# Will this change to a Trainium2 kernel pass its check?

The kernel runs 3 model parts in a row (falcon, hunyuan, whisper) on the 8 cores of one Trainium2 chip. It is written with Tile and Bass and kept as a source tree under src/, which a build step joins into one file. The check builds it, runs it in the instruction-level simulator with the race detector on, and compares the outputs with a reference. The source before the change passes.

## The change

~~~diff
--- a/src/common/ffn.py
+++ b/src/common/ffn.py
@@ -30,10 +30,10 @@
         self.env, self.weight, self.mh, self.bias = env, weight, mh, bias
         self.send_at, self.recv_at, self.n = send_at, recv_at, 0
     def run(self, pieces, m0, count, rows, close, banks, sum_banks, stream=None):
-        env, t, i, n = self.env, rows.stop - rows.start, self.n % len(self.send_at), 0
+        env, t, n = self.env, rows.stop - rows.start, 0
+        send = env.tile("send", [128, 8, count, t], BF, self.send_at[self.n % len(self.send_at)])
+        recv = env.tile("recv", [128, 8, count, t], BF, self.recv_at[self.n % len(self.recv_at)])
         self.n += 1
-        send = env.tile("send", [128, 8, count, t], BF, self.send_at[i])
-        recv = env.tile("recv", [128, 8, count, t], BF, self.recv_at[i])
         for j in range(count):
             c = slice(128 * (m0 + j), 128 * (m0 + j) + 128)
             for hid, place, view in pieces:
--- a/src/common/stream.py
+++ b/src/common/stream.py
@@ -40,10 +40,20 @@
             self.queue.pop(0)
             tile = self.env.tile(load.name, load.shape, BF, at)
             for dst, src in load.parts:
-                self.env.nc.sync.dma_start(out=dst(tile), in_=src)
+                self.load(dst(tile), src)
             self.live.append((load.name, at, load.bytes))
             self.tiles[load.name] = tile
             self.at = at + load.bytes
+    def load(self, tile, src):
+        self.env.nc.sync.dma_start(out=tile, in_=src)
+    def side(self, load, at):
+        tile = self.env.tile(load.name, load.shape, BF, at)
+        for dst, src in load.parts:
+            self.load(dst(tile), src)
+        self.tiles[load.name] = tile
+    def hold(self, *aps):
+        sp = self.env.nc.sync
+        sp.keepalive_nop([sp.lower_ap(ap) for ap in aps])
     def take(self, name):
         assert name in self.tiles, f"{name} has no room yet; ring holds {[e[0] for e in self.live]}"
         return self.tiles[name]
--- a/src/common/vectors.py
+++ b/src/common/vectors.py
@@ -10,7 +10,7 @@
         nc.vector.memset(raw[:], 0.0)
     at, views = 0, {}
     for (key, v, w), n in zip(entries, counts):
-        nc.scalar.dma_start(out=raw[at:at + n, 0:w], in_=v[:].rearrange("(k p) -> k p", p=w))
+        env.stream.load(raw[at:at + n, 0:w], v[:].rearrange("(k p) -> k p", p=w))
         views[key] = out[:, at:at + n]
         at += n
     turned = env.bank(name + "_ps", [128, total], BF, bank)
@@ -20,12 +20,19 @@
 def row(env, name, v, span):
     n = v.shape[0]
     t = env.tile(name, [1, n], BF, span)
-    env.nc.scalar.dma_start(out=t[:], in_=v[:].unsqueeze(0))
+    env.stream.load(t[:], v[:].unsqueeze(0))
+    return t
+def rows_of(env, name, vs, span):
+    t = env.tile(name, [1, sum(v.shape[0] for v in vs)], BF, span)
+    at = 0
+    for v in vs:
+        env.stream.load(t[:, at:at + v.shape[0]], v[:].unsqueeze(0))
+        at += v.shape[0]
     return t
 def spread(env, name, v, p, span):
     n = v.shape[0]
     t = env.tile(name, [p, n], BF, span)
-    env.nc.scalar.dma_start(out=t[:], in_=v[:].unsqueeze(0).broadcast_to([p, n]))
+    env.stream.load(t[:], v[:].unsqueeze(0).broadcast_to([p, n]))
     return t
 def add_row(env, ps, bias, rows, start=True, stop=False):
     env.nc.tensor.matmul(ps, env.consts.ones[0:1, 0:rows], bias, start=start, stop=stop)
--- a/src/falcon/alibi.py
+++ b/src/falcon/alibi.py
@@ -3,7 +3,7 @@
 def constant_rows(env, plan, temp):
     nc, g = env.nc, env.nc.gpsimd
     slope = env.tile("f_slope", [HEADS, 1], BF, temp)
-    nc.scalar.dma_start(out=slope[:], in_=env.ins["falcon_slope"][:].unsqueeze(1))
+    env.stream.load(slope[:], env.ins["falcon_slope"][:].unsqueeze(1))
     pos = env.tile("f_pos", [HEADS, T], F32, temp)
     g.iota(pos[:], pattern=[[1, T]], base=0, channel_multiplier=0, allow_small_or_imprecise_dtypes=True)
     slope_f = env.tile("f_slope_f", [HEADS, 1], F32, temp)
--- a/src/falcon/ffn.py
+++ b/src/falcon/ffn.py
@@ -4,7 +4,7 @@
 from src.falcon.config import KD, MH, NEXT_M, PIECE
 FIRST = ((0, 3), (3, 3), (6, 3), (9, 2))
 LATER = ((NEXT_M, 3), (NEXT_M + 3, 2))
-SLOT = 3 * OWN2 * 8 * 2
+SLOT, SENDS, RECVS = 3 * OWN2 * 8 * 2, 4, 3
 def up(env, cols, h, hid, banks):
     def weight(k, m):
         return env.stream.take(f"f_wup{k // 4 * 4}")[:, k % 4, 128 * m:128 * m + 128]
--- a/src/falcon/plan.py
+++ b/src/falcon/plan.py
@@ -15,8 +15,8 @@
     return up + [rows(f"f_wdn{m}", ins["falcon_w_down"], 128 * m, 2) for m in range(0, MH, 2)]
 class Plan:
     def __init__(self, env, work):
-        self.small = work.sub(14 * 1024, "falcon small")
-        self.att = work.sub(24 * 1024, "falcon att")
+        self.small = work.sub(10 * 1024, "falcon small")
+        self.att = work.sub(25088, "falcon att")
         self.rest = work.sub(work.left, "falcon rest")
         att = self.att.again()
         self.q = env.tile("f_q", [128, HEADS, T], BF, att)
--- a/src/falcon/stages.py
+++ b/src/falcon/stages.py
@@ -40,12 +40,18 @@
                     env.stream.pump()
             qkv.project(env, plan, cols, bv, h, 128 * i0, 128 * n, (2, 3, 4, 5, 6))
         env.stream.done(*[f"f_w{w}{part}" for part in range(2) for w in "qkv"])
-    def attention(self):
-        env, plan = self.env, self.plan
+    def attention(self, before_mix):
+        env, plan, ins = self.env, self.plan, self.env.ins
         span = plan.rest.again()
         self.all_mix = env.tile("f_all_mix", [128, 2, 8, 128], BF, span)
         mixes = [env.tile("f_mix", [128, 8, 128], BF, span) for _ in range(2)]
         top, att = RowMax(env, plan, span), Attend(env, plan, span)
+        self.own = env.tile("f_own", [128, D], BF, span)
+        mix.fetch_own(env, ins["falcon_x"], self.own)
+        self.gain, self.bias = spread(env, "f_gm", ins["falcon_g_m"], 128, span), spread(env, "f_bm", ins["falcon_b_m"], 128, span)
+        self.b_o = row(env, "f_bo", ins["falcon_b_o"], plan.small)
+        self.b_down = row(env, "f_bdn", ins["falcon_b_down"], plan.small)
+        before_mix(span)
         top.run(0, (0, 1, 2), 7)
         for head in range(HEADS):
             pair = head // 2
@@ -57,16 +63,12 @@
             if head % 2:
                 att.turn(rows, mixes[pair][:], 7)
                 env.exchange.all_to_all(self.all_mix[:, pair, :, :], mixes[pair][:])
+        env.stream.hold(self.all_mix[:, 1, :, :])
     def output(self):
-        env, ins, plan = self.env, self.env.ins, self.plan
-        late = plan.att.again()
-        b_o = row(env, "f_bo", ins["falcon_b_o"], plan.small)
-        own = env.tile("f_own", [128, D], BF, late)
-        g, b = spread(env, "f_gm", ins["falcon_g_m"], 128, late), spread(env, "f_bm", ins["falcon_b_m"], 128, late)
+        env, plan = self.env, self.plan
         self.x1 = env.tile("f_x1", [128, D], F32, plan.att.end - D * 4)
-        mix.fetch_own(env, ins["falcon_x"], own)
-        self.norm = Norm2(env, own, self.x1, g, b, plan.small, late)
-        mix.project(env, self.all_mix, b_o, self.norm, (0, 1, 2, 3))
+        self.norm = Norm2(env, self.own, self.x1, self.gain, self.bias, plan.small, plan.rest.end - D * 2)
+        mix.project(env, self.all_mix, self.b_o, self.norm, (0, 1, 2, 3))
         self.norm.finish()
     def send(self):
         env = self.env
@@ -78,6 +80,8 @@
         self.alls = [env.tile("f_h2all", [128, 8, KD, PIECE], BF, span) for _ in range(4)]
         for q in range(4):
             self.norm.send(q, self.alls[q], span, 4 + q % 2)
+            if q % 2 == 0:
+                env.stream.hold(self.alls[q][:])
     def up(self):
         env = self.env
         for h, hid in zip(self.alls, (self.hid_x[:, :, 0:256], self.hid_x[:, :, 256:512], self.hid_y, self.hid_b)):
@@ -85,18 +89,18 @@
         env.stream.done(*[f"f_wup{k}" for k in range(0, KD, 4)])
     def down_first(self, hand_over):
         env = self.env
-        b_down = row(env, "f_bdn", env.ins["falcon_b_down"], self.plan.small)
         self.y = env.tile("f_y", [128, D], BF, hand_over)
-        at = [self.slots.take(ffn.SLOT) for _ in range(4)]
-        self.down = ffn.Down(env, b_down, self.x1, self.y, self.hid_x, self.hid_y, self.hid_b, at[0:2], at[2:4])
+        at = [self.slots.take(ffn.SLOT) for _ in range(ffn.SENDS + ffn.RECVS)]
+        self.down = ffn.Down(env, self.b_down, self.x1, self.y, self.hid_x, self.hid_y, self.hid_b, at[:ffn.SENDS], at[ffn.SENDS:])
         self.down.first((0, 1, 2, 3, 4), (5, 6))
     def down_later(self, banks, sum_banks, stream):
         env = self.env
         self.down.later(banks, sum_banks, stream)
         env.stream.done(*[f"f_wdn{m}" for m in range(0, MH, 2)])
-        every = env.nc.dram_tensor("falcon_every", [8, 128, D], BF, addr_space="Shared")
-        env.exchange.gather(every[:, :, :], self.y[:], "R p f -> S R p f", stream)
+        self.every = env.nc.dram_tensor("falcon_every", [8, 128, D], BF, addr_space="Shared")
+        env.exchange.gather(self.every[:, :, :], self.y[:], "R p f -> S R p f", stream)
+    def store(self):
         for block in BLOCKS:
-            dst, src = rows_in_order(every, *block, D)(env.outs[0])
-            env.nc.sync.dma_start(out=dst, in_=src)
+            dst, src = rows_in_order(self.every, *block, D)(self.env.outs[0])
+            self.env.nc.sync.dma_start(out=dst, in_=src)
 
--- a/src/hunyuan/config.py
+++ b/src/hunyuan/config.py
@@ -10,7 +10,7 @@
 SCALE = 0.106600358
 ROOT = float(E) ** 0.5
 N4 = D // 4
-CHUNKS = ((0, 4), (4, 4), (8, 3))
+CHUNKS = ((0, 3), (3, 3), (6, 3), (9, 2))
 K_AUG = 98
 V_W = E + 2
 
--- a/src/hunyuan/cross_kv.py
+++ b/src/hunyuan/cross_kv.py
@@ -1,15 +1,14 @@
 from src.common.norms import head_norm
 from src.common.turn import turn_all
 from src.common.types import BF, F32
-from src.common.vectors import add_row
+from src.common.vectors import add_row, rows_of
 from src.hunyuan.config import E, EPS, KM, MEM, MEM_D, MINE, V_W
-def run(env, gain, k_all, v_all, temp, banks):
-    nc, ins = env.nc, env.ins
+def inputs(env, temp):
     mem = env.tile("h_mem", [128, 2, MEM_D], BF, temp)
-    nc.scalar.dma_start(out=mem[:], in_=ins["hunyuan_mem"][:, :].rearrange("(j p) c -> p j c", p=128))
-    bias = env.tile("h_bckv", [1, 2 * MINE * E], BF, temp)
-    for i, n in enumerate(("ck", "cv")):
-        nc.scalar.dma_start(out=bias[:, MINE * E * i:MINE * E * (i + 1)], in_=ins[f"hunyuan_b_{n}"][:].unsqueeze(0))
+    env.stream.load(mem[:], env.ins["hunyuan_mem"][:, :].rearrange("(j p) c -> p j c", p=128))
+    return mem, rows_of(env, "h_bckv", [env.ins["hunyuan_b_ck"], env.ins["hunyuan_b_cv"]], temp)
+def run(env, mem, bias, gain, k_all, v_all, temp, banks):
+    nc = env.nc
     mem_t = env.tile("h_mem_t", [128, 2, KM, 128], BF, temp)
     k_mine = env.tile("h_k_mine", [E, MINE, MEM], BF, temp)
     v_mine = env.tile("h_v_mine", [128, 2, MINE, V_W], BF, temp)
@@ -26,7 +25,6 @@
         head_norm(env, kn[:], [ps[:, 0:MINE * E]], MINE, E, EPS, part, "h_ck")
         env.evac.copy(v_mine[:, j, :, 0:E], ps[:, MINE * E:].rearrange("p (h e) -> p h e", h=MINE))
         turn_all(env, k_mine[:, :, 128 * j:128 * j + 128], kn[:].rearrange("p h e -> p (h e)"), 128, E, MINE, banks[:1], scale=gain)
-    env.stream.done("h_wckv")
-    env.exchange.gather(k_all[:].rearrange("p r h t -> p r (h t)"), k_mine[:].rearrange("p h t -> p (h t)"))
-    env.exchange.gather(v_all[:].rearrange("p r j h e -> p r (j h e)"), v_mine[:].rearrange("p j h e -> p (j h e)"))
+    env.exchange.gather(k_all[:].rearrange("p r h t -> p r (h t)"), k_mine[:].rearrange("p h t -> p (h t)"), stream="side")
+    env.exchange.gather(v_all[:].rearrange("p r j h e -> p r (j h e)"), v_mine[:].rearrange("p j h e -> p (j h e)"), stream="side")
 
--- a/src/hunyuan/ffn.py
+++ b/src/hunyuan/ffn.py
@@ -7,6 +7,8 @@
         self.env, self.name, self.n, self.x, self.gate, self.y, self.stream = env, name, n, x, gate, y, stream
     def gather(self, h_t, first, span):
         env = self.env
+        self.bytes = span.sub(9 * KD * self.n * 2 + 64)
+        span = self.bytes.again()
         mine = env.tile(self.name + "_mine", [128, KD, self.n], BF, span)
         self.h = env.tile(self.name + "_hall", [128, 8, KD, self.n], BF, span)
         env.nc.gpsimd.tensor_copy(mine[:], h_t[:, :, first:first + self.n])
@@ -23,8 +25,8 @@
             self.pieces.append((hid, lambda send, j, cores=cores: send[:, cores, j, :], lambda ps: ps.rearrange("p (r t) -> p r t", t=self.n)))
     def down(self, bias, chunks, span, banks, sum_banks):
         env, n = self.env, self.n
-        size = max(c for _, c in chunks) * n * 8 * 2
-        at = [span.take(size) for _ in range(4 if len(chunks) > 1 else 2)]
+        size, slots = max(c for _, c in chunks) * n * 8 * 2, self.bytes.again() if len(chunks) > 1 else span
+        at = [slots.take(size) for _ in range(4 if len(chunks) > 1 else 2)]
         half = len(at) // 2
         sums = ffn.Sums(env, lambda m, c: env.stream.take(f"h_wdn{m // 2 * 2}")[:, m % 2, c], MH, bias, at[:half], at[half:])
         temp = env.tile(self.name + "_yt", [n, 512], F32, span)
--- a/src/hunyuan/modulate.py
+++ b/src/hunyuan/modulate.py
@@ -1,17 +1,23 @@
 from src.common.types import ACTF, ALU, BF, F32
-from src.common.vectors import add_row, columns, row
+from src.common.vectors import add_row, row
 from src.hunyuan.config import D, KD, OWN
 WIDTH = 6 * D // 8
 PART = WIDTH // 3
-def compute(env, temp, banks):
-    nc, ins = env.nc, env.ins
-    cond = columns(env, "h_cond", [("c", ins["hunyuan_cond"][0, :], 128)], temp, temp, banks[0])["c"]
+def inputs(env, temp):
+    cond = env.tile("h_cond", [KD, 128], BF, temp)
+    env.stream.load(cond[:], env.ins["hunyuan_cond"][0, :].rearrange("(k p) -> k p", p=128))
+    return cond, row(env, "h_bmod", env.ins["hunyuan_b_mod"], temp)
+def compute(env, cond, bias, temp, banks):
+    nc = env.nc
+    ps = env.bank("h_cond_ps", [128, KD], BF, banks[0])
+    nc.tensor.transpose(ps[:], cond[:], env.consts.ident[0:KD, 0:KD])
+    c = env.tile("h_cond_col", [128, KD], F32, temp)
     th = env.tile("h_tanh", [128, KD], F32, temp)
     s = env.tile("h_silu", [128, KD], BF, temp)
-    nc.scalar.activation(th[:], cond, ACTF.Tanh, scale=0.5)
-    nc.vector.scalar_tensor_tensor(th[:], th[:], 1.0, cond, ALU.add, ALU.mult)
+    nc.vector.tensor_copy(c[:], ps[:])
+    nc.scalar.activation(th[:], c[:], ACTF.Tanh, scale=0.5)
+    nc.vector.scalar_tensor_tensor(th[:], th[:], 1.0, c[:], ALU.add, ALU.mult)
     nc.vector.tensor_scalar_mul(s[:], th[:], 0.5)
-    bias = row(env, "h_bmod", ins["hunyuan_b_mod"], temp)
     out = env.tile("h_mod_row", [1, WIDTH], F32, temp)
     w = env.stream.take("h_wmod")
     for n in range(3):
@@ -21,16 +27,15 @@
         for k in range(KD):
             nc.tensor.matmul(ps[:], s[:, k:k + 1], w[:, k, c], start=False, stop=k == KD - 1)
         env.evac.copy(out[:, c], ps[:])
-    env.stream.done("h_wmod")
     mine = nc.dram_tensor("h_mod_mine", [WIDTH], F32)
     every = nc.dram_tensor("h_mod_all", [6 * D], F32)
     nc.gpsimd.dma_start(out=mine[:].unsqueeze(0), in_=out[:])
-    env.exchange.gather(every[:], mine[:], "R e -> S (R e)")
+    env.exchange.gather(every[:], mine[:], "R e -> S (R e)", "side")
     return every
 def fetch(env, every, span, temp, bank):
     nc = env.nc
     raw = env.tile("h_mod_raw", [6 * KD, 128], F32, temp)
-    nc.scalar.dma_start(out=raw[:], in_=every[:].rearrange("(k p) -> k p", p=128))
+    nc.gpsimd.dma_start(out=raw[:], in_=every[:].rearrange("(k p) -> k p", p=128))
     cols = env.tile("h_mod_col", [128, 6 * KD], F32, span)
     ps = env.bank("h_mod_turn", [128, 6 * KD], F32, bank)
     nc.tensor.transpose(ps[:], raw[:], env.consts.ident32[0:6 * KD, 0:6 * KD])
@@ -40,7 +45,7 @@
     gates = []
     for j in (2, 5):
         g = env.tile(f"h_gate{j}", [OWN, D], F32, span)
-        nc.scalar.dma_start(out=g[:], in_=every[D * j:D * j + D].unsqueeze(0).broadcast_to([OWN, D]))
+        nc.gpsimd.dma_start(out=g[:], in_=every[D * j:D * j + D].unsqueeze(0).broadcast_to([OWN, D]))
         gates.append(g)
     part = {j: cols[:, KD * j:KD * j + KD] for j in range(6)}
     return part, gates
--- a/src/hunyuan/stages.py
+++ b/src/hunyuan/stages.py
@@ -3,41 +3,48 @@
 from src.common.owners import BLOCKS, MORE, NEXT, rows_in_order
 from src.common.turn import turn_all
 from src.common.types import ALU, BF, F32
-from src.common.vectors import add_row, columns, row
-from src.hunyuan import cross, cross_kv, modulate, qkv
+from src.common.vectors import add_row, columns, row, rows_of
+from src.hunyuan import cross, cross_kv, modulate, plan, qkv
 from src.hunyuan.config import CHUNKS, D, E, EPS, HEADS, K_AUG, KD, MEM, MH, MINE, N4, OWN, ROOT, SCALE, T, TILES, V_W
 from src.hunyuan.ffn import ALL_CHUNKS, Part
 from src.hunyuan.self_attn import SelfAttention
 class Hunyuan:
     def __init__(self, env, keep):
-        self.env, self.keep = env, keep
-        self.k_all = env.tile("h_k_all", [E, 8, MINE, MEM], BF, keep)
-        self.v_all = env.tile("h_v_all", [128, 8, 2, MINE, V_W], BF, keep)
+        self.env, self.small = env, keep.sub(1024)
+        self.keep = keep.sub(keep.left)
+    def fetch(self, temp):
+        env, ins = self.env, self.env.ins
+        w_mod, w_ckv = plan.loads_before(ins)
+        env.stream.side(w_ckv, temp)
+        self.text = cross_kv.inputs(env, temp)
+        self.cond = modulate.inputs(env, temp)
+        env.stream.side(w_mod, self.keep.start)
     def before(self, temp, banks):
-        env, ins = self.env, self.env.ins
+        env, ins, keep = self.env, self.env.ins, self.keep
         span = temp.again()
-        g = columns(env, "h_gain", [(n, ins[f"hunyuan_g_{n}"], E) for n in ("qn", "kn", "cqn", "ckn")], self.keep, span, banks[0])
+        g = columns(env, "h_gain", [(n, ins[f"hunyuan_g_{n}"], E) for n in ("qn", "kn", "cqn", "ckn")], self.small, span, banks[0])
         for n in g:
             env.nc.vector.tensor_scalar_mul(g[n], g[n], ROOT * (SCALE if "q" in n else 1.0))
         self.gain = {n: v[0:E, :] for n, v in g.items()}
-        self.b_up = columns(env, "h_bup", [("b", ins["hunyuan_b_up"], 128)], self.keep, span, banks[0])["b"]
-        every = modulate.compute(env, span, banks)
-        self.mod, self.gates = modulate.fetch(env, every, self.keep, span, banks[0])
-        cross_kv.run(env, self.gain["ckn"], self.k_all, self.v_all, temp.again(), banks)
+        self.b_up = columns(env, "h_bup", [("b", ins["hunyuan_b_up"], 128)], self.small, span, banks[0])["b"]
+        every = modulate.compute(env, *self.cond, span, banks)
+        self.k_all = env.tile("h_k_all", [E, 8, MINE, MEM], BF, keep)
+        self.v_all = env.tile("h_v_all", [128, 8, 2, MINE, V_W], BF, keep)
+        self.mod, self.gates = modulate.fetch(env, every, keep, span, banks[0])
+        cross_kv.run(env, *self.text, self.gain["ckn"], self.k_all, self.v_all, temp.again(), banks)
     def attention_input(self, x, temp, span):
-        env = self.env
+        env, ins = self.env, self.env.ins
         self.x = x
+        self.rows = rows_of(env, "h_bqkv", [ins[f"hunyuan_b_{n}"] for n in "qkv"], temp), row(env, "h_bo", ins["hunyuan_b_o"], temp)
         mine = env.tile("h_ht", [128, KD, OWN], BF, temp)
         self.h = env.tile("h_hall", [128, KD, T], BF, span)
         norm_turn(env, mine, x, EPS, self.mod[1], self.mod[0], temp, "h_n1", (6, 7))
         env.exchange.gather(self.h[:].rearrange("p k (r t) -> p k r t", t=OWN), mine[:], "R p k t -> S p k R t")
+        env.stream.hold(self.h[:])
     def attention(self, work):
         env, ins, nc, x, h = self.env, self.env.ins, self.env.nc, self.x, self.h
         span = work.again()
-        bias = env.tile("h_bqkv", [1, 3 * MINE * E], BF, span)
-        for i, n in enumerate("qkv"):
-            nc.scalar.dma_start(out=bias[:, MINE * E * i:MINE * E * (i + 1)], in_=ins[f"hunyuan_b_{n}"][:].unsqueeze(0))
-        b_o = row(env, "h_bo", ins["hunyuan_b_o"], span)
+        bias, b_o = self.rows
         q, k = (env.tile(n, [128, MINE, T], BF, span) for n in ("h_q", "h_k"))
         v = env.tile("h_v", [128, TILES, MINE, V_W], BF, span)
         nc.gpsimd.memset(q[64:128, :, :], 0.0)
@@ -97,7 +104,7 @@
         self.h_t = env.tile("h_h3t", [128, KD, OWN], BF, span)
         norm_turn(env, self.h_t, self.x1[:], EPS, self.mod[4], self.mod[3], temp, "h_n3", (6, 7))
         self.x_more = env.tile("h_x_more", [MORE, D], F32, span)
-        env.nc.scalar.dma_start(out=self.x_more[:], in_=self.x1[NEXT:OWN, :])
+        env.nc.gpsimd.dma_start(out=self.x_more[:], in_=self.x1[NEXT:OWN, :])
     def feed_forward(self, part, first, groups, chunks, span, banks, sum_banks):
         part.gather(self.h_t, first, span)
         part.up(self.b_up, groups, span, banks)
--- a/src/schedule.py
+++ b/src/schedule.py
@@ -5,7 +5,7 @@
 from src.common.exchange import Exchange
 from src.common.owners import NEXT
 from src.common.stream import Stream
-from src.common.types import BF
+from src.common.types import BF, ENG
 from src.falcon import plan as falcon_plan
 from src.falcon.stages import Falcon
 from src.hunyuan import plan as hunyuan_plan
@@ -17,7 +17,8 @@
 SBUF = 190 * 1024
 CONST, HAND, KEEP, RING = 2560, 4096, 27 * 1024, 62 * 1024
 def run(tc, ins, outs):
-    with tc.sbuf_pool(name="sbuf", bufs=1) as sbuf, tc.psum_pool(name="psum", bufs=1) as psum:
+    pools = tc.sbuf_pool(name="sbuf", bufs=1), tc.psum_pool(name="psum", bufs=1)
+    with pools[0] as sbuf, pools[1] as psum, tc.manual_schedule(engines={ENG.SP}):
         env = Env(tc, ins, outs, Arena(sbuf, psum))
         span = Span(0, SBUF, "sbuf")
         env.consts = Consts(env, span.sub(CONST, "constants"))
@@ -26,26 +27,26 @@
         hand_over = span.sub(HAND, "hand-over")
         keep = span.sub(KEEP, "what does not depend on the layer before")
         work = span.sub(span.left, "work")
-        env.stream.plan(falcon_plan.qkv_loads(ins) + falcon_plan.out_loads(ins) + hunyuan_plan.loads_before(ins))
+        env.stream.plan(falcon_plan.qkv_loads(ins) + falcon_plan.out_loads(ins))
         env.stream.plan(falcon_plan.ffn_loads(ins) + hunyuan_plan.loads(ins))
         env.stream.plan(whisper_plan.loads_before(ins) + whisper_plan.loads(ins))
         falcon, hunyuan = Falcon(env, work.again()), Hunyuan(env, keep)
         falcon.projections()
-        falcon.attention()
+        falcon.attention(hunyuan.fetch)
         falcon.output()
         falcon.send()
-        free = Span(falcon.plan.att.start, 12 * 1024)
-        hunyuan.before(free, (6, 7))
+        free = Span(falcon.plan.att.start, 16896)
+        hunyuan.before(free.again(), (6, 7))
         falcon.up()
         falcon.down_first(hand_over.again())
-        spare = Span(falcon.slots.at, work.end - falcon.slots.at)
-        hunyuan.attention_input(falcon.y[0:OWN, 0:D], free.again(), spare)
+        hunyuan.attention_input(falcon.y[0:OWN, 0:D], Span(work.end - 12 * 1024, 12 * 1024), free.again())
         falcon.down_later((0, 1, 2, 3), (4, 5), "late")
-        hunyuan.attention(Span(work.start, spare.start - work.start))
+        hunyuan.attention(Span(free.end, work.end - 12 * 1024 - free.end))
+        falcon.store()
         hunyuan.cross_attention()
-        hunyuan.norm3(hunyuan.work.again(), spare.again())
-        span = Span(work.start + 11 * 1024, spare.start - 17 * 1024 - work.start)
-        hunyuan.feed_next(env.tile("h_y_next", [NEXT, D], BF, hand_over.again()), spare.again(), (0, 1, 2), (3, 4, 5))
+        hunyuan.norm3(hunyuan.work.again(), free.again())
+        span = Span(hunyuan.work.start + 11 * 1024, hunyuan.work.end - hunyuan.work.start - 11 * 1024)
+        hunyuan.feed_next(env.tile("h_y_next", [NEXT, D], BF, hand_over.again()), free.again(), (0, 1, 2), (3, 4, 5))
         hunyuan.feed_more(span.again(), (0, 1, 2), (3, 4), "late")
         hunyuan.store("late")
         late = work.again()
--- a/src/whisper/cross_kv.py
+++ b/src/whisper/cross_kv.py
@@ -12,7 +12,7 @@
     w_ck, w_cv = env.stream.take("w_wck"), env.stream.take("w_wcv")
     for j in range(R_TILES):
         m = env.tile("w_mem", [128, D], BF, mem_at[j % 4])
-        nc.scalar.dma_start(out=m[:], in_=ins["whisper_mem"][128 * j:128 * j + 128, :])
+        env.stream.load(m[:], ins["whisper_mem"][128 * j:128 * j + 128, :])
         cols = slice(128 * j, 128 * j + 128)
         turn_all(env, mem_t[:, :, cols], m, 128, 128, KD, banks[0:2])
         ps = env.bank("w_cv_ps", [128, G], F32, banks[2 + j % 2])
--- a/src/whisper/stages.py
+++ b/src/whisper/stages.py
@@ -1,6 +1,6 @@
 from src.common.norms import norm_turn
 from src.common.types import BF, F32
-from src.common.vectors import columns, row
+from src.common.vectors import columns, row, rows_of
 from src.whisper import cross, cross_kv, ffn, self_attn, wide
 from src.whisper.config import D, E, EPS, G, HEADS, K_AUG, KD, MEM, R_TILES, SCALE, T, V_W
 class Whisper:
@@ -24,9 +24,7 @@
         x1, x2 = (env.tile(n, [T, D], F32, work) for n in ("w_x1", "w_x2"))
         span = work.sub(work.left)
         rest = span.again()
-        bias = env.tile("w_bqkv", [1, 3 * G], BF, rest)
-        for i, n in enumerate("qkv"):
-            nc.scalar.dma_start(out=bias[:, G * i:G * i + G], in_=ins[f"whisper_b_{n}"][:].unsqueeze(0))
+        bias = rows_of(env, "w_bqkv", [ins[f"whisper_b_{n}"] for n in "qkv"], rest)
         b_o, b_cq, b_co, b_up, b_down = (row(env, f"w_b{n}", ins[f"whisper_b_{n}"], rest) for n in ("o", "cq", "co", "up", "down"))
         q_t, k_t = (env.tile(n, [128, HEADS, T], BF, rest) for n in ("w_q", "w_k"))
         v = env.tile("w_v", [T, HEADS, V_W], BF, rest)
~~~

## Review

The change moves many loads onto the SP queue, puts SP under a manual schedule and relocates spans of memory. This look asks in which order src/falcon/stages.py places and uses its tiles before the change.

~~~text
$ cat -n src/falcon/stages.py | sed -n '1,80p'
1	from src.common.owners import BLOCKS, rows_in_order
2	from src.common.types import BF, F32
3	from src.common.vectors import columns, row, spread
4	from src.falcon import ffn, mix, qkv
5	from src.falcon.alibi import constant_rows
6	from src.falcon.attend import Attend
7	from src.falcon.config import D, E, HEADS, KD, MH, PIECE, T, TILES
8	from src.falcon.norm1 import Norm1
9	from src.falcon.norm2 import Norm2
10	from src.falcon.plan import Plan
11	from src.falcon.scores import RowMax
12	GROUPS = ((0, 1), (1, 1), (2, 2), (4, 2), (6, 2))
13	class Falcon:
14	    def __init__(self, env, work):
15	        self.env, self.plan = env, Plan(env, work)
16	    def projections(self):
17	        env, plan, ins = self.env, self.plan, self.env.ins
18	        span = plan.rest.again()
19	        n1 = Norm1(env, span)
20	        xs = [n1.fetch(i) for i in range(2)]
21	        env.stream.pump("f_wk1")
22	        xs.append(n1.fetch(2))
23	        env.stream.pump("f_wv1")
24	        xs += [n1.fetch(i) for i in range(3, 5)]
25	        cols = self.cols = columns(env, "f_vec", [
26	            ("g_a", ins["falcon_g_a"], 128), ("b_a", ins["falcon_b_a"], 128), ("b_q", ins["falcon_b_q"], 128),
27	            ("b_k", ins["falcon_b_k"], 128), ("b_up", ins["falcon_b_up"], 128)], plan.small, span, 7)
28	        cols["b_q8"] = env.tile("f_bq8", [128, 2], F32, plan.small)[:]
29	        env.nc.vector.tensor_scalar_mul(cols["b_q8"], cols["b_q"], qkv.SCALE)
30	        bv = row(env, "f_bv", ins["falcon_b_v"], plan.small)
31	        constant_rows(env, plan, span.sub(10 * 1024 + 128))
32	        h_at = [span.take(KD * 256 * 2) for _ in range(2)]
33	        for g, (i0, n) in enumerate(GROUPS):
34	            h = env.tile("f_h", [128, KD, 128 * n], BF, h_at[g % 2])
35	            for i in range(i0, i0 + n):
36	                n1.run(i, xs[i], cols, h, 128 * (i - i0), (0, 1))
37	                if i + 5 < TILES:
38	                    xs.append(n1.fetch(i + 5))
39	                elif i + 5 == TILES:
40	                    env.stream.pump()
41	            qkv.project(env, plan, cols, bv, h, 128 * i0, 128 * n, (2, 3, 4, 5, 6))
42	        env.stream.done(*[f"f_w{w}{part}" for part in range(2) for w in "qkv"])
43	    def attention(self):
44	        env, plan = self.env, self.plan
45	        span = plan.rest.again()
46	        self.all_mix = env.tile("f_all_mix", [128, 2, 8, 128], BF, span)
47	        mixes = [env.tile("f_mix", [128, 8, 128], BF, span) for _ in range(2)]
48	        top, att = RowMax(env, plan, span), Attend(env, plan, span)
49	        top.run(0, (0, 1, 2), 7)
50	        for head in range(HEADS):
51	            pair = head // 2
52	            if head + 1 < HEADS:
53	                top.run(head + 1, (0, 1, 2), 7)
54	            if head % 2 == 0:
55	                rows = env.tile("f_rows", [128, TILES, 2 * E], BF, att.rows_at[pair])
56	            att.head(head, rows, (3, 4), (5, 6))
57	            if head % 2:
58	                att.turn(rows, mixes[pair][:], 7)
59	                env.exchange.all_to_all(self.all_mix[:, pair, :, :], mixes[pair][:])
60	    def output(self):
61	        env, ins, plan = self.env, self.env.ins, self.plan
62	        late = plan.att.again()
63	        b_o = row(env, "f_bo", ins["falcon_b_o"], plan.small)
64	        own = env.tile("f_own", [128, D], BF, late)
65	        g, b = spread(env, "f_gm", ins["falcon_g_m"], 128, late), spread(env, "f_bm", ins["falcon_b_m"], 128, late)
66	        self.x1 = env.tile("f_x1", [128, D], F32, plan.att.end - D * 4)
67	        mix.fetch_own(env, ins["falcon_x"], own)
68	        self.norm = Norm2(env, own, self.x1, g, b, plan.small, late)
69	        mix.project(env, self.all_mix, b_o, self.norm, (0, 1, 2, 3))
70	        self.norm.finish()
71	    def send(self):
72	        env = self.env
73	        span = self.plan.rest.again()
74	        self.hid_x = env.tile("f_hidx", [128, MH, 512], BF, span)
75	        self.hid_y = env.tile("f_hidy", [128, MH, 256], BF, span)
76	        self.hid_b = env.tile("f_hidb", [128, MH, 256], BF, span)
77	        self.slots = span.again_from()
78	        self.alls = [env.tile("f_h2all", [128, 8, KD, PIECE], BF, span) for _ in range(4)]
79	        for q in range(4):
80	            self.norm.send(q, self.alls[q], span, 4 + q % 2)
~~~

The memory hazard on norm2 is open, as its late span becomes an integer address. This look asks which tiles src/falcon/norm2.py takes from that argument.

~~~text
$ cat -n src/falcon/norm2.py | sed -n '1,75p'
1	from src.common.norms import inv_sqrt
2	from src.common.turn import turn_rows
3	from src.common.types import ALU, BF, F32
4	from src.falcon.config import D, EPS, KD, PIECE
5	class Norm2:
6	    def __init__(self, env, own, x1, gain, bias, small, span):
7	        self.env, self.own, self.x1, self.gain, self.bias, self.small = env, own, x1, gain, bias, small
8	        self.stats = env.tile("f_n2_st", [128, 4, 6], F32, small)
9	        self.mv = env.tile("f_n2_mv", [128, 2], F32, small)
10	        self.inv = env.tile("f_n2_inv", [128, 1], F32, small)
11	        self.h = env.tile("f_h2", [128, D], BF, span)
12	    def take(self, n, ps):
13	        nc, c = self.env.nc, slice(512 * n, 512 * n + 512)
14	        nc.vector.tensor_tensor(self.x1[:, c], ps, self.own[:, c], ALU.add)
15	        nc.vector.bn_stats(self.stats[:, n, :], self.x1[:, c])
16	    def finish(self):
17	        env, nc = self.env, self.env.nc
18	        nc.vector.bn_aggr(self.mv[:], self.stats[:])
19	        inv_sqrt(env, self.inv[:], self.mv[:, 1:2], EPS, self.small, "f_n2")
20	        for n in range(4):
21	            c = slice(512 * n, 512 * n + 512)
22	            nc.vector.tensor_scalar(self.h[:, c], self.x1[:, c], self.mv[:, 0:1], self.inv[:], ALU.subtract, ALU.mult)
23	            nc.vector.tensor_tensor(self.h[:, c], self.h[:, c], self.gain[:, c], ALU.mult)
24	            nc.vector.tensor_tensor(self.h[:, c], self.h[:, c], self.bias[:, c], ALU.add)
25	    def send(self, piece, everyone, span, bank):
26	        env = self.env
27	        mine = env.tile("f_h2t", [128, KD, PIECE], BF, span)
28	        turn_rows(env, mine[:], self.h, PIECE * piece, PIECE, 128, KD, bank)
29	        env.exchange.gather(everyone[:].rearrange("p r k t -> p r (k t)"), mine[:].rearrange("p k t -> p (k t)"))
~~~

This look asks for the constants that set the sizes of the tiles in all configurations.

~~~text
$ grep -rnE '^[A-Z][A-Z_0-9, ]* = ' src
src/hunyuan/config.py:2:T, D, HID = 768, 1408, 6144
src/hunyuan/config.py:3:OWN, TILES = OWN2, 6
src/hunyuan/config.py:4:HEADS, E = 16, 88
src/hunyuan/config.py:5:MINE = 2
src/hunyuan/config.py:6:KD, MH = D // 128, HID // 8 // 128
src/hunyuan/config.py:7:MEM, MEM_D = 256, 1024
src/hunyuan/config.py:8:KM = MEM_D // 128
src/hunyuan/config.py:9:EPS = 1e-6
src/hunyuan/config.py:10:SCALE = 0.106600358
src/hunyuan/config.py:11:ROOT = float(E) ** 0.5
src/hunyuan/config.py:12:N4 = D // 4
src/hunyuan/config.py:13:CHUNKS = ((0, 4), (4, 4), (8, 3))
src/hunyuan/config.py:14:K_AUG = 98
src/hunyuan/config.py:15:V_W = E + 2
src/hunyuan/modulate.py:4:WIDTH = 6 * D // 8
src/hunyuan/modulate.py:5:PART = WIDTH // 3
src/hunyuan/plan.py:4:SPEC = {
src/hunyuan/self_attn.py:4:HALF = T // 2
src/hunyuan/ffn.py:37:ALL_CHUNKS = ((0, D // 128),)
src/hunyuan/qkv.py:6:QK = 2 * MINE * E
src/whisper/config.py:1:T, D, HID = 96, 1280, 5120
src/whisper/config.py:2:HEADS, E = 5, 64
src/whisper/config.py:3:G = HEADS * E
src/whisper/config.py:4:KD, MH = D // 128, HID // 8 // 128
src/whisper/config.py:5:MEM = 1536
src/whisper/config.py:6:R_TILES = MEM // 128
src/whisper/config.py:7:EPS = 1e-5
src/whisper/config.py:8:SCALE = 0.125
src/whisper/config.py:9:N4 = D // 4
src/whisper/config.py:10:CHUNKS = ((0, 128), (128, 128), (256, 64))
src/whisper/config.py:11:K_AUG = 66
src/whisper/config.py:12:V_W = E + 2
src/whisper/config.py:13:SLICE = D // 8
src/whisper/plan.py:4:SPEC = {
src/schedule.py:17:SBUF = 190 * 1024
src/schedule.py:18:CONST, HAND, KEEP, RING = 2560, 4096, 27 * 1024, 62 * 1024
src/common/owners.py:1:NEXT, MORE, REST = 12, 84, 32
src/common/owners.py:2:OWN2 = NEXT + MORE
src/common/owners.py:3:BLOCKS = ((0, NEXT, 0), (NEXT, MORE, 8 * NEXT), (OWN2, REST, 8 * OWN2))
src/common/arena.py:3:ALIGN = 32
(75 lines in all)
~~~

In src/schedule.py before() runs after Falcon send(), so the tiles that the new fetch(temp) puts in the Falcon rest span live through send(). The constants of Falcon did not print in that list. This look asks for them, to size the tiles of that span.

~~~text
$ grep -rnE = src/falcon/config.py
1:T, D, HID = 1024, 2048, 8192
2:HEADS, E = 4, 64
3:EPS = 1e-5
4:TILES = T // 128
5:KD = D // 128
6:MH = HID // 8 // 128
7:PIECE = 32
8:K_AUG = 69
9:V_W = E + 2
10:NEXT_M = 11
~~~

RowMax takes its tiles in the rest span before the new inputs. This look asks for their sizes in src/falcon/scores.py.

~~~text
$ cat -n src/falcon/scores.py | sed -n '1,45p'
1	from src.common.softmax import max_rows, split_max
2	from src.common.types import ALU, AX, BF, F32
3	from src.falcon.config import E, K_AUG, TILES
4	class RowMax:
5	    def __init__(self, env, plan, span):
6	        self.env, self.plan = env, plan
7	        self.at = [(span.take(TILES * 2 * 4), span.take(TILES * 4)) for _ in range(2)]
8	        self.pad = [env.tile("f_pad", [128, TILES, E + 2], BF, span) for _ in range(2)]
9	        for t in self.pad:
10	            env.nc.gpsimd.memset(t[:], 0.0)
11	    def run(self, head, banks, turn_bank):
12	        env, nc, q, k, c = self.env, self.env.nc, self.plan.q, self.plan.k, self.env.consts
13	        part = env.tile("f_max2", [128, TILES, 2], F32, self.at[head % 2][0])
14	        low = env.tile("f_max", [128, TILES], F32, self.at[head % 2][1])
15	        n = 0
16	        for i in range(TILES):
17	            width = 128 * (i + 1)
18	            for c0 in range(0, width, 512):
19	                w = min(512, width - c0)
20	                ps = env.bank("f_s_ps", [128, w], F32, banks[n % len(banks)])
21	                n += 1
22	                last = c0 + w == width
23	                nc.tensor.matmul(ps[:], q[0:K_AUG, head, 128 * i:128 * i + 128], k[0:K_AUG, head, c0:c0 + w], start=True, stop=not last)
24	                if last:
25	                    nc.tensor.matmul(ps[:, w - 128:w], c.ident[:], c.upper[:], start=False, stop=True)
26	                nc.vector.reduce_max(part[:, i, c0 // 512:c0 // 512 + 1], ps[:], axis=AX.X)
27	        nc.vector.tensor_copy(low[:, 0:4], part[:, 0:4, 0])
28	        nc.vector.tensor_tensor(low[:, 4:8], part[:, 4:8, 0], part[:, 4:8, 1], ALU.max)
29	        pad = self.pad[head % 2]
30	        split_max(env, low[:], pad, E)
31	        for half in range(2):
32	            max_rows(env, pad, slice(4 * half, 4 * half + 4), E, q[E:E + 2, head, 512 * half:512 * half + 512], turn_bank)
~~~

Attend takes its tiles in the rest span before the new inputs as well. This look asks for their sizes in src/falcon/attend.py.

~~~text
$ cat -n src/falcon/attend.py | sed -n '1,60p'
1	from src.common.owners import BLOCKS, owner_major
2	from src.common.softmax import weigh
3	from src.common.types import ACTF, BF, F32
4	from src.falcon.config import E, K_AUG, T, TILES
5	START = [sum(T - 128 * i for i in range(j)) for j in range(TILES + 1)]
6	class Attend:
7	    def __init__(self, env, plan, span):
8	        self.env, self.plan = env, plan
9	        self.p_at = [span.take(START[-1] * 2) for _ in range(2)]
10	        self.rows_at = [span.take(TILES * 2 * E * 2) for _ in range(2)]
11	        self.inv = [env.tile("f_inv", [128, TILES], F32, span) for _ in range(2)]
12	        self.n = 0
13	    def head(self, head, rows, banks, out_banks):
14	        env, v = self.env, self.plan.v
15	        p = env.tile("f_p", [128, START[-1]], BF, self.p_at[head % 2])
16	        inv = self.inv[head % 2]
17	        for half in range(2):
18	            for j in range(4 * half + 4):
19	                self.weights(head, p, j, max(128 * j, 512 * half), 512 * half + 512, banks)
20	            tiles = slice(4 * half, 4 * half + 4)
21	            weigh(env, lambda i: [(j, p[:, START[j] + 128 * (i - j):][:, 0:128]) for j in range(i + 1)],
22	                  lambda j: v[:, j, head, 0:E + 1], tiles, E, rows[:, tiles, E * (head % 2):E * (head % 2) + E], inv[:, tiles], out_banks[half])
23	    def weights(self, head, p, j, lo, hi, banks):
24	        env, nc, q, k, c = self.env, self.env.nc, self.plan.q, self.plan.k, self.env.consts
25	        ps = env.bank("f_st_ps", [128, hi - lo], F32, banks[self.n % len(banks)])
26	        self.n += 1
27	        diagonal = lo == 128 * j
28	        nc.tensor.matmul(ps[:], k[0:K_AUG, head, 128 * j:128 * j + 128], q[0:K_AUG, head, lo:hi], start=True, stop=not diagonal)
29	        if diagonal:
30	            nc.tensor.matmul(ps[:, 0:128], c.ident[:], c.lower[:], start=False, stop=True)
31	        at = START[j] + lo - 128 * j
32	        nc.scalar.activation(p[:, at:at + hi - lo], ps[:], ACTF.Exp)
33	    def turn(self, rows, out, bank):
34	        env, nc = self.env, self.env.nc
35	        ps = env.bank("f_turn_ps", [128, T], BF, bank)
36	        for i in range(TILES):
37	            nc.tensor.transpose(ps[:, 128 * i:128 * i + 128], rows[:, i, :], env.consts.ident[:])
38	        for row, n, first in BLOCKS:
39	            env.evac.copy(out[:, :, row:row + n], owner_major(ps[:], first, n))
~~~

The question what Tile does with an old tile whose bytes a new tile takes is open. This look asks where the docs speak of offsets, overlap, release and the manual schedule.

~~~text
$ grep -rnE 'offset=|overlap|manual_schedule|released|streams?=' docs
(library or docs, not printed)
~~~

The sizes read give the rest offsets: h_wckv starts at 45376, after all_mix, mixes, RowMax, Attend, own, gain and bias, and alls[3] with the first f_h2t reaches 40960 to 50176. The grep pointed to docs/trainium-docs/programming-models/02-tile.md line 48. This look asks what Tile does with a tile read after its bytes were overwritten.

~~~text
$ cat -n docs/trainium-docs/programming-models/02-tile.md | sed -n '44,74p'
(library or docs, not printed)
~~~

The page says at line 48, of tiles placed with offset=, that Tile holds back the first write to a tile until earlier-written tiles that share its bytes are no longer used; line 58 gives an example. The open hazard is a cycle: f_h2t over h_wckv, the SP hold on alls[0], and the later SP loads of before(). This look asks which tile and which bank the last readers of h_wckv and the bias need in src/hunyuan/cross_kv.py before the change.

~~~text
$ cat -n src/hunyuan/cross_kv.py | sed -n '6,34p'
6	def run(env, gain, k_all, v_all, temp, banks):
7	    nc, ins = env.nc, env.ins
8	    mem = env.tile("h_mem", [128, 2, MEM_D], BF, temp)
9	    nc.scalar.dma_start(out=mem[:], in_=ins["hunyuan_mem"][:, :].rearrange("(j p) c -> p j c", p=128))
10	    bias = env.tile("h_bckv", [1, 2 * MINE * E], BF, temp)
11	    for i, n in enumerate(("ck", "cv")):
12	        nc.scalar.dma_start(out=bias[:, MINE * E * i:MINE * E * (i + 1)], in_=ins[f"hunyuan_b_{n}"][:].unsqueeze(0))
13	    mem_t = env.tile("h_mem_t", [128, 2, KM, 128], BF, temp)
14	    k_mine = env.tile("h_k_mine", [E, MINE, MEM], BF, temp)
15	    v_mine = env.tile("h_v_mine", [128, 2, MINE, V_W], BF, temp)
16	    nc.vector.memset(v_mine[:], 1.0)
17	    w = env.stream.take("h_wckv")
18	    for j in range(2):
19	        part = temp.again_from()
20	        turn_all(env, mem_t[:, j, :, :], mem[:, j, :], 128, 128, KM, banks[:1])
21	        ps = env.bank("h_ckv_ps", [128, 2 * MINE * E], F32, banks[1])
22	        add_row(env, ps[:], bias[:], 128)
23	        for k in range(KM):
24	            nc.tensor.matmul(ps[:], mem_t[:, j, k, :], w[:, k, :], start=False, stop=k == KM - 1)
25	        kn = env.tile("h_kn", [128, MINE, E], BF, part)
26	        head_norm(env, kn[:], [ps[:, 0:MINE * E]], MINE, E, EPS, part, "h_ck")
27	        env.evac.copy(v_mine[:, j, :, 0:E], ps[:, MINE * E:].rearrange("p (h e) -> p h e", h=MINE))
28	        turn_all(env, k_mine[:, :, 128 * j:128 * j + 128], kn[:].rearrange("p h e -> p (h e)"), 128, E, MINE, banks[:1], scale=gain)
29	    env.stream.done("h_wckv")
30	    env.exchange.gather(k_all[:].rearrange("p r h t -> p r (h t)"), k_mine[:].rearrange("p h t -> p (h t)"))
31	    env.exchange.gather(v_all[:].rearrange("p r j h e -> p r (j h e)"), v_mine[:].rearrange("p j h e -> p (j h e)"))
~~~

The chain also depends on where columns puts its raw tile and its bank. This look asks for src/common/vectors.py lines 1 to 32.

~~~text
$ cat -n src/common/vectors.py | sed -n '1,32p'
1	from src.common.types import BF, F32
2	def columns(env, name, entries, span, temp, bank):
3	    nc = env.nc
4	    counts = [v.shape[0] // w for _, v, w in entries]
5	    total = sum(counts)
6	    assert total <= 128
7	    raw = env.tile(name + "_raw", [total, 128], BF, temp)
8	    out = env.tile(name + "_col", [128, total], F32, span)
9	    if any(w < 128 for _, _, w in entries):
10	        nc.vector.memset(raw[:], 0.0)
11	    at, views = 0, {}
12	    for (key, v, w), n in zip(entries, counts):
13	        nc.scalar.dma_start(out=raw[at:at + n, 0:w], in_=v[:].rearrange("(k p) -> k p", p=w))
14	        views[key] = out[:, at:at + n]
15	        at += n
16	    turned = env.bank(name + "_ps", [128, total], BF, bank)
17	    nc.tensor.transpose(turned[:], raw[:], env.consts.ident[0:total, 0:total])
18	    nc.vector.tensor_copy(out[:], turned[:])
19	    return views
20	def row(env, name, v, span):
21	    n = v.shape[0]
22	    t = env.tile(name, [1, n], BF, span)
23	    env.nc.scalar.dma_start(out=t[:], in_=v[:].unsqueeze(0))
24	    return t
25	def spread(env, name, v, p, span):
26	    n = v.shape[0]
27	    t = env.tile(name, [p, n], BF, span)
28	    env.nc.scalar.dma_start(out=t[:], in_=v[:].unsqueeze(0).broadcast_to([p, n]))
29	    return t
30	def add_row(env, ps, bias, rows, start=True, stop=False):
31	    env.nc.tensor.matmul(ps, env.consts.ones[0:1, 0:rows], bias, start=start, stop=stop)
~~~

The meaning of a manual engine for order decides the chain. This look asks where the docs pages describe manual_schedule.

~~~text
$ grep -rnE manual_schedule docs/trainium-docs
(library or docs, not printed)
~~~

The grep pointed to docs/trainium-docs/programming-models/02-tile.md line 184: inside the region, a listed engine issues in written order. The lines of src/common/vectors.py put raw at the start of free, and the change loads it on SP. This look asks what that page says of a manual order that a wait contradicts.

~~~text
$ cat -n docs/trainium-docs/programming-models/02-tile.md | sed -n '182,215p'
(library or docs, not printed)
~~~

The page says at line 206 that the written order has to be able to run: the compile ends in a deadlock when the slot an instruction needs can be freed by nothing but an instruction written after it on its own engine. Offsets in rest: all_mix, mixes 8192; RowMax 192 + 2112; Attend 18432 + 4096 + 64; own, gain, bias 12288; sum 45376. This run is to answer whether the build refuses the cycle.

## Verdict

1. The change loads h_wckv (5632 bytes), the text and condition inputs in Falcon rest at 45376 to 58176, but reads them in hunyuan.before, written after send. SP is in manual order.
2. Before, h_wckv and h_wmod lay in the ring, and the other inputs in att, loaded by ACT.
3. In send, hid tiles end at 16384 and the four f_h2all at 49152; the first f_h2t takes 49152 to 50176, on h_wckv, which ends at 51008. By 02-tile.md line 48 its write waits for the last h_wckv matmul in cross_kv.run.
4. Those matmuls need h_mem_t, placed at the start of free, on the bytes of h_gain_raw. Its write waits for the transpose of h_gain_raw, which needs its load, now on SP.
5. On SP that load stands behind hold(alls[0]), which reads the gather of the first f_h2t. The cycle closes. A second one: f_h2 starts at 61440 - 4096 = 57344, on h_bmod (56064 to 58176), whose reader uses bank 6 or 7 work behind the same loads, likely.
6. Closed: send and receive slots, 16384 + 7 * 4608 = 48640, below 49152; x1 at 25088 - 8192 = 16896, the end of free.
7. Open, weighed low: order of the "side" collectives, the other ring loads, Hunyuan feed-forward slots and the Whisper loads. The cycle weighs most: the build likely reports a deadlock.

Forecast: deadlock.

## The check

~~~text
tile_stack_falcon_hunyuan_whisper.py: 43 modules, 1507 lines
E   concourse.bass_interp.DeadlockException: Deadlock detected!
E   Tile h_ckv_ps_2219 (needed by I-2220, InstMatmult from src/common/vectors.py:38) is waiting for a slot of tag 'offset=14336 bytes=2048 bufs=1 align_bytes=32' of pool 'psum' (bufs=1); all of that tag's slots are held by h_mod_ps_2157.
E   Tile h_q_3790 (needed by I-3793, InstMemset from src/hunyuan/stages.py:50) is waiting for a slot of tag 'offset=124928 bytes=3072 bufs=1 align_bytes=32' of pool 'sbuf' (bufs=1); live tiles on the bytes of that tag's free slots: f_x1_1884.
E   Tile h_k_3791 (needed by I-3794, InstMemset from src/hunyuan/stages.py:51) is waiting for a slot of tag 'offset=128000 bytes=3072 bufs=1 align_bytes=32' of pool 'sbuf' (bufs=1); live tiles on the bytes of that tag's free slots: f_x1_1884.
E   Tile f_h2_1888 (needed by I-2000, InstTensorScalarPtr from src/falcon/norm2.py:22) is waiting for a slot of tag 'offset=190464 bytes=4096 bufs=1 align_bytes=32' of pool 'sbuf' (bufs=1); live tiles on the bytes of that tag's free slots: h_bmod_1248.
E   If the tiles on a line above must be live at the same time, raise bufs= for their tag or give some of them another tag.
E   If tiles on the same bytes must be live at the same time, give one of them other bytes, for example with offset= or a larger ring window.
Core 0 deadlocked waiting for tile slot h_ckv_ps_2219 (space=PSUM, bytes=262144, tag=Some("offset=14336 bytes=2048 bufs=1 align_bytes=32_psum_98")) in I-2220
Core 0 deadlocked waiting for tile slot h_q_3790 (space=SB, bytes=393216, tag=Some("offset=124928 bytes=3072 bufs=1 align_bytes=32_sbuf_95")) in I-3793
Core 0 deadlocked waiting for tile slot h_k_3791 (space=SB, bytes=393216, tag=Some("offset=128000 bytes=3072 bufs=1 align_bytes=32_sbuf_95")) in I-3794
Core 0 deadlocked waiting for tile slot h_k_3791 (space=SB, bytes=393216, tag=Some("offset=128000 bytes=3072 bufs=1 align_bytes=32_sbuf_95")) in I-3795
Core 0 deadlocked waiting for tile slot f_h2_1888 (space=SB, bytes=524288, tag=Some("offset=190464 bytes=4096 bufs=1 align_bytes=32_sbuf_95")) in I-2000
Core 0 deadlocked waiting for tile slot f_h2_1888 (space=SB, bytes=524288, tag=Some("offset=190464 bytes=4096 bufs=1 align_bytes=32_sbuf_95")) in I-2003
Core 0 deadlocked waiting for tile slot f_h2_1888 (space=SB, bytes=524288, tag=Some("offset=190464 bytes=4096 bufs=1 align_bytes=32_sbuf_95")) in I-2006
Core 0 deadlocked waiting for tile slot f_h2_1888 (space=SB, bytes=524288, tag=Some("offset=190464 bytes=4096 bufs=1 align_bytes=32_sbuf_95")) in I-2009
(cores stuck: [0]; every core's waits and its program are in check.log)
1 failed
~~~

## Finding the cause

The output names f_h2 (offset 190464) blocked by h_bmod, as in step 5 of the verdict, and h_ckv_ps blocked by h_mod_ps. It does not print what keeps h_bmod and h_mod_ps live. This look asks what check.log says of SP, the nops, h_mod_ps and h_wmod.

~~~text
$ grep -rnE 'SP|KeepAlive|keepalive|h_mod_ps|h_wmod|h_gain_raw|h_bmod|stream.py' check.log
164:Core 0, ins I-2042, InstNoOp from src/common/stream.py:56 deadlocked waiting for instruction I-2041, InstRemoteWaitInc from src/common/exchange.py:11 to complete in instruction I-2042
501:Core 0, ins I-2089, InstNoOp from src/common/stream.py:56 deadlocked waiting for instruction I-2088, InstRemoteWaitInc from src/common/exchange.py:11 to complete in instruction I-2089
502:Core 0, ins I-2089, InstNoOp from src/common/stream.py:56 deadlocked waiting for instruction I-2042, InstNoOp from src/common/stream.py:56 to start in instruction I-2089
680:Core 0, ins I-2116, InstDMACopy from src/common/stream.py:48 deadlocked waiting for instruction I-2089, InstNoOp from src/common/stream.py:56 to start in instruction I-2116
681:Core 0, ins I-2117, InstDMACopy from src/common/stream.py:48 deadlocked waiting for instruction I-2116, InstDMACopy from src/common/stream.py:48 to start in instruction I-2117
682:Core 0, ins I-2118, InstDMACopy from src/common/stream.py:48 deadlocked waiting for instruction I-2117, InstDMACopy from src/common/stream.py:48 to start in instruction I-2118
683:Core 0, ins I-2119, InstDMACopy from src/common/stream.py:48 deadlocked waiting for instruction I-2118, InstDMACopy from src/common/stream.py:48 to start in instruction I-2119
684:Core 0, ins I-2121, InstMatmult from src/common/vectors.py:17 deadlocked waiting for instruction I-2117, InstDMACopy from src/common/stream.py:48 to complete in instruction I-2121
685:Core 0, ins I-2121, InstMatmult from src/common/vectors.py:17 deadlocked waiting for instruction I-2118, InstDMACopy from src/common/stream.py:48 to complete in instruction I-2121
686:Core 0, ins I-2121, InstMatmult from src/common/vectors.py:17 deadlocked waiting for instruction I-2119, InstDMACopy from src/common/stream.py:48 to complete in instruction I-2121
687:Core 0, ins I-2121, InstMatmult from src/common/vectors.py:17 deadlocked waiting for instruction I-2116, InstDMACopy from src/common/stream.py:48 to complete in instruction I-2121
693:Core 0, ins I-2129, InstDMACopy from src/common/stream.py:48 deadlocked waiting for instruction I-2119, InstDMACopy from src/common/stream.py:48 to start in instruction I-2129
694:Core 0, ins I-2131, InstMatmult from src/common/vectors.py:17 deadlocked waiting for instruction I-2129, InstDMACopy from src/common/stream.py:48 to complete in instruction I-2131
865:Core 0, ins I-2218, InstTensorCopy from src/common/evac.py:16 deadlocked waiting for instruction I-2129, InstDMACopy from src/common/stream.py:48 to start in instruction I-2218
975:Core 0, ins I-2264, InstTensorCopy from src/common/evac.py:16 deadlocked waiting for instruction I-2129, InstDMACopy from src/common/stream.py:48 to start in instruction I-2264
2582:Core 0, ins I-2886, InstDMACopy from src/common/stream.py:48 deadlocked waiting for instruction I-2129, InstDMACopy from src/common/stream.py:48 to start in instruction I-2886
[cut]
~~~

The printed lines answer for SP, but name neither h_bmod nor h_mod_ps: I-2042, a nop of hold(), waits for the gather wait I-2041; I-2089 stands behind it, and the loads I-2116 to I-2129 of before() behind that; the transpose I-2121 waits for I-2116 to I-2119. This run is to answer whether placing the two holds behind those loads removes the cycle.

SP issues in written order since the change listed it in manual_schedule in src/schedule.py. The lines added to send() in src/falcon/stages.py hold SP on alls[0] and alls[2]. check.log line 164 shows that nop I-2042 waits for the gather wait I-2041, and lines 680 to 683 and 693 show the h_gain and h_bup loads behind the nops. That gather needs f_h2. By the message f_h2 at 190464 waits for h_bmod, whose last read in modulate.compute comes likely after the bank work on those loads; the message also shows h_ckv_ps behind h_mod_ps. So the nop waits for a gather that needs loads written behind the nop. The hold in send(), written ahead of hunyuan.before, set it off. With both holds in up(), SP issues the loads of before() first and still holds the later ring loads.

~~~diff
--- a/src/falcon/stages.py
+++ b/src/falcon/stages.py
@@ -80,10 +80,10 @@
         self.alls = [env.tile("f_h2all", [128, 8, KD, PIECE], BF, span) for _ in range(4)]
         for q in range(4):
             self.norm.send(q, self.alls[q], span, 4 + q % 2)
-            if q % 2 == 0:
-                env.stream.hold(self.alls[q][:])
     def up(self):
         env = self.env
+        for q in (0, 2):
+            env.stream.hold(self.alls[q][:])
         for h, hid in zip(self.alls, (self.hid_x[:, :, 0:256], self.hid_x[:, :, 256:512], self.hid_y, self.hid_b)):
             ffn.up(env, self.cols, h, hid, (0, 1, 2, 3))
         env.stream.done(*[f"f_wup{k}" for k in range(0, KD, 4)])
~~~

The build likely finds an order, because the loads of h_gain and h_bup no longer stand behind a gather that waits for them, and the comparison likely passes. The risk left is a second cycle through the collective of modulate on the side stream, whose result must come ahead of the first f_h2t.

~~~text
tile_stack_falcon_hunyuan_whisper.py: 43 modules, 1507 lines
Relative error of output 0 in the simulator: 4.651e-03
Relative error of output 1 in the simulator: 5.015e-03
Relative error of output 2 in the simulator: 6.527e-03
1 passed
~~~

The fix was run again with one part left out at a time (lines of the changed kernel):
- src/falcon/stages.py:83: needed; without it: E   concourse.bass_interp.DeadlockException: Deadlock detected!
- src/falcon/stages.py:87: not needed, the check passes without it.

What is left of the fix, which passes:

~~~diff
--- a/src/falcon/stages.py
+++ b/src/falcon/stages.py
@@ -80,8 +80,6 @@
         self.alls = [env.tile("f_h2all", [128, 8, KD, PIECE], BF, span) for _ in range(4)]
         for q in range(4):
             self.norm.send(q, self.alls[q], span, 4 + q % 2)
-            if q % 2 == 0:
-                env.stream.hold(self.alls[q][:])
     def up(self):
         env = self.env
         for h, hid in zip(self.alls, (self.hid_x[:, :, 0:256], self.hid_x[:, :, 256:512], self.hid_y, self.hid_b)):
~~~

## Why

In the changed kernel, send() in src/falcon/stages.py holds SP on alls[0] and alls[2], ahead of the h_gain and h_bup loads of hunyuan.before. SP is listed in manual_schedule, and inside that region a listed engine issues in written order (02-tile.md). check.log shows nop I-2042 waiting for gather wait I-2041, and those loads behind the nops. The build message shows f_h2, which feeds the gather, waiting for the bytes of h_bmod. That the last read of h_bmod depends on the loads is inferred, and no run isolates that link or separates the two holds. What failed was these holds written ahead of the h_gain and h_bup loads; what held was no such hold ahead of them, as in the source before, with the holds in up(), and with them removed.

Read before the verdict: src/falcon/stages.py:1-80, src/falcon/norm2.py:1-75, src/falcon/scores.py:1-45, src/falcon/attend.py:1-60, docs/trainium-docs/programming-models/02-tile.md:44-74, src/hunyuan/cross_kv.py:6-34, src/common/vectors.py:1-32, docs/trainium-docs/programming-models/02-tile.md:182-215.
